# Will this change to a Trainium2 kernel pass its check?

The kernel runs 3 model parts in a row (falcon3, mt5d, qwen306) on the 8 cores of one Trainium2 chip. It is written with Tile and Bass and kept as a source tree under src/, which a build step joins into one file. The check builds it, runs it in the instruction-level simulator with the race detector on, and compares the outputs with a reference. The source before the change passes.

## The change

~~~diff
--- a/src/falcon3/wo.py
+++ b/src/falcon3/wo.py
@@ -47,5 +47,5 @@
 def send_squares(k):
     k.x.gather(k.f.ssq_all[:], k.f.ssq[:], "R p f -> S (R p) f")
 def send_residual(k):
-    k.x.scatter(k.f.x1_own[:], k.f.x1b[:], "R p S f -> S p R f", block=True)
+    k.x.scatter(k.f.x1_own[:], k.f.x1b[:], "R p S f -> S p R f")
 
--- a/src/mt5d/plan.py
+++ b/src/mt5d/plan.py
@@ -1,21 +1,21 @@
 from src.common.arena import BF16, F32
-from src.common.stages import F_ATT, F_DOWN, F_DOWN2, F_FFN, F_FFN2, F_FRONT, M_CO, M_CROSS, M_FFN, M_MID, M_OUT, M_QKV, M_SELF, Q_ATT, Q_QKV
+from src.common.stages import F_DOWN2, F_FFN, F_FFN2, M_CO, M_CROSS, M_FFN, M_MID, M_OUT, M_QKV, M_SELF, Q_ATT, Q_QKV
 class Plan:
     def __init__(self, a):
         self.w_in = {}
         D = a.region("D")
-        self.mem = D.take("m_mem", [128, 2, 768], BF16, (F_FRONT, F_ATT))
-        self.memT = D.take("m_memT", [128, 6, 160], BF16, (F_FRONT, F_ATT))
-        self.wck = D.take("m_wck", [128, 6, 384], BF16, (F_FRONT, F_ATT))
-        self.wcv = D.take("m_wcv", [128, 6, 384], BF16, (F_FRONT, F_ATT))
+        self.mem = D.take("m_mem", [128, 2, 768], BF16, (F_FFN, M_QKV))
+        self.memT = D.take("m_memT", [128, 6, 160], BF16, (F_FFN, M_QKV))
+        self.wck = D.take("m_wck", [128, 6, 384], BF16, (F_FFN, M_QKV))
+        self.wcv = D.take("m_wcv", [128, 6, 384], BF16, (F_FFN, M_QKV))
         X = a.region("X")
-        self.ck = X.take("m_ck", [128, 3, 160], BF16, (F_ATT, F_DOWN))
-        self.cv = X.take("m_cv", [128, 384], BF16, (F_ATT, F_DOWN))
-        self.cv2 = X.take("m_cv2", [32, 384], BF16, (F_ATT, F_DOWN))
-        D = a.region("D")
-        self.ck_all = D.take("m_ck_all", [128, 8, 480], BF16, (F_FFN, M_CROSS))
-        self.cv_all = D.take("m_cv_all", [128, 8, 384], BF16, (F_FFN, M_CROSS))
-        self.cv_tail = D.take("m_cv_tail", [128, 768], BF16, (F_FFN, M_CROSS))
+        self.ck = X.take("m_ck", [128, 3, 160], BF16, (M_QKV, M_SELF))
+        self.cv = X.take("m_cv", [128, 384], BF16, (M_QKV, M_SELF))
+        self.cv2 = X.take("m_cv2", [32, 384], BF16, (M_QKV, M_SELF))
+        C = a.region("C")
+        self.ck_all = C.take("m_ck_all", [128, 8, 480], BF16, (M_SELF, M_CROSS))
+        self.cv_all = C.take("m_cv_all", [128, 8, 384], BF16, (M_SELF, M_CROSS))
+        self.cv_tail = C.take("m_cv_tail", [128, 768], BF16, (M_SELF, M_CROSS))
         A = a.region("A")
         for n, last in (("wq", M_QKV), ("wk", M_QKV), ("wv", M_QKV), ("wo", M_MID), ("wcq", M_MID)):
             setattr(self, n, A.take("m_" + n, [128, 6, 768], BF16, (F_FFN, last)))
--- a/src/mt5d/qkv.py
+++ b/src/mt5d/qkv.py
@@ -40,7 +40,7 @@
     p = k.m
     k.x.gather(p.k_all[:], p.k[:].rearrange("p i n -> p (i n)"), "R p f -> S p R f")
     for u in range(2):
-        k.x.gather(p.v_all[u][:], p.v[12 * u:12 * u + 12, :], "R p f -> S (R p) f")
+        k.x.gather(p.v_all[u][:], p.v[12 * u:12 * u + 12, :], "R p f -> S (R p) f", block=u == 1)
 def query(k, name, bank, factor=None, sums=None):
     p = k.m
     w = getattr(p, name)
--- a/src/qwen306/plan.py
+++ b/src/qwen306/plan.py
@@ -6,12 +6,12 @@
         B = a.region("B1")
         self.v_past = B.take("q_v_past", [128, 16, 4, 128], BF16, (F_FFN2 + 1, Q_ATT))
         self.k_rows = B.take("q_k_rows", [128, 16, 4, 128], BF16, (F_FFN2 + 1, Q_QKV))
-        C = a.region("C")
-        self.kT = C.take("q_kT", [128, 16, 512], BF16, (M_SELF, Q_ATT))
-        self.gate = C.take("q_gate", [128, 8, 384], BF16, (M_SELF, Q_FFN))
-        self.up = C.take("q_up", [128, 8, 384], BF16, (M_SELF, Q_FFN))
-        self.sum1 = C.take("q_sum1", [128, 8, 128], BF16, (M_CO, Q_OUT))
-        self.sum2 = C.take("q_sum2", [128, 8, 128], BF16, (M_CO, Q_OUT))
+        self.kT = a.region("C", 16).take("q_kT", [128, 16, 512], BF16, (M_SELF, Q_ATT))
+        D = a.region("D")
+        self.gate = D.take("q_gate", [128, 8, 384], BF16, (M_SELF, Q_FFN))
+        self.up = D.take("q_up", [128, 8, 384], BF16, (M_SELF, Q_FFN))
+        self.sum1 = a.region("X").take("q_sum1", [128, 8, 128], BF16, (M_CO, Q_OUT))
+        self.sum2 = a.region("B0", 29.5).take("q_sum2", [128, 8, 128], BF16, (M_CO, Q_OUT))
         A = a.region("A")
         late = (M_SELF, Q_OUT)
         self.wq = A.take("q_wq", [128, 8, 256], BF16, late)
--- a/src/schedule.py
+++ b/src/schedule.py
@@ -23,8 +23,7 @@
         k.c.load_core(k)
         load.qkv(k)
         load.wo(k)
-        m_load.memory(k)
-        load.gate_up(k, 0, "gate")
+        load.gate_up(k, 0)
         k.c.make_rest(k)
         front.run(k, attention.start)
         front.own_x(k)
@@ -36,12 +35,7 @@
         attention.second(k)
     attention.send(k, 1)
     with Section(k):
-        memory.turn(k)
-        warm(k, 4, 4)
-        memory.project(k)
-        k.w.hold(warm(k, 4, 1))
-        load.gate_up(k, 0, "up")
-        warm(k, 4, 9)
+        warm(k, 4, 14)
     for t in range(2):
         with Section(k):
             wo.run(k, t)
@@ -61,6 +55,7 @@
             load.gate_up(k, group)
         load.down(k)
         m_load.first(k, "kvq")
+        m_load.memory(k)
         m_load.second(k)
         ffn.finish(k, lambda: tables(k, SILU))
         down.first(k)
@@ -84,10 +79,12 @@
     with Section(k):
         qkv.keys_values(k, factor)
     qkv.send(k)
-    memory.send(k)
     with Section(k):
         qkv.query(k, "wq", 4, factor)
-        warm(k, 7, 10)
+        memory.turn(k)
+        warm(k, 1, 2)
+        memory.project(k)
+    memory.send(k)
     with Section(k):
         m_attention.run(k)
         out.add_to_x(k, "wo", 7)
~~~

## Review

The change moves memory loading and projection later, moves tiles between regions C, D, X and B0, and shifts a block flag. src/schedule.py is the file in which the change moves the memory calls. In what order do the sections run before the change, from the first line to the 80th?

~~~text
$ cat -n src/schedule.py | sed -n '1,80p'
1	from src.common.consts import Consts
2	from src.common.exchange import Exchange
3	from src.common.kernel import Kernel
4	from src.common.lines import Section
5	from src.common.norms import Columns
6	from src.common.warm import warm
7	from src.falcon3 import attention, down, ffn, front, load, plan, reduce, wo
8	from src.mt5d import attention as m_attention, cross, ffn as m_ffn, load as m_load, memory, out, plan as m_plan, qkv, reduce as m_reduce
9	from src.qwen306 import attention as q_attention, cache, ffn as q_ffn, load as q_load, plan as q_plan, qkv as q_qkv
10	LN_EXP, SILU, GELU = "natural_log_exp_and_others", "silu_and_others", "gelu_apprx_tanh_and_others"
11	def tables(k, name):
12	    k.act.preload_act_table_set(name)
13	def falcon3(k):
14	    p = k.f
15	    with Section(k):
16	        tables(k, LN_EXP)
17	        k.rank = k.pe.partition_id()
18	        load.x(k)
19	        k.c.make(k)
20	        load.gain(k)
21	        load.turn_rows(k)
22	        k.c.load(k)
23	        k.c.load_core(k)
24	        load.qkv(k)
25	        load.wo(k)
26	        m_load.memory(k)
27	        load.gate_up(k, 0, "gate")
28	        k.c.make_rest(k)
29	        front.run(k, attention.start)
30	        front.own_x(k)
31	        warm(k, 7, 2)
32	        attention.first(k)
33	        k.section.uses("PVAG", *k.c.all)
34	    attention.send(k, 0)
35	    with Section(k):
36	        attention.second(k)
37	    attention.send(k, 1)
38	    with Section(k):
39	        memory.turn(k)
40	        warm(k, 4, 4)
41	        memory.project(k)
42	        k.w.hold(warm(k, 4, 1))
43	        load.gate_up(k, 0, "up")
44	        warm(k, 4, 9)
45	    for t in range(2):
46	        with Section(k):
47	            wo.run(k, t)
48	        wo.send(k, t)
49	    with Section(k):
50	        wo.squares(k)
51	        wo.residual(k)
52	        k.w.hold(warm(k, 4, 23))
53	        load.gate_up(k, 1)
54	    wo.send_squares(k)
55	    wo.send_residual(k)
56	    with Section(k):
57	        ffn.start(k, 0)
58	    with Section(k):
59	        ffn.start(k, 1)
60	        for group in (2, 3):
61	            load.gate_up(k, group)
62	        load.down(k)
63	        m_load.first(k, "kvq")
64	        m_load.second(k)
65	        ffn.finish(k, lambda: tables(k, SILU))
66	        down.first(k)
67	        down.product(k, (4, 5))
68	    down.send(k, 0)
69	def mt5d(k):
70	    p = k.m
71	    with Section(k):
72	        down.product(k, range(6, 13))
73	        k.w.hold(k.f.tile_in[9])
74	        m_load.third(k)
75	        q_load.keys(k, 0, 2)
76	    with Section(k):
77	        tables(k, LN_EXP)
78	        qkv.begin(k, reduce.add_up(k, 0, 4, k.V))
79	        qkv.mask(k)
80	        down.product(k, (13,))
~~~

Lines 26, 39 and 41 of src/schedule.py are among the calls that the change moves. How do lines 80 to 140 of src/schedule.py order the sections and sends that follow?

~~~text
$ cat -n src/schedule.py | sed -n '80,140p'
80	        down.product(k, (13,))
81	        factor = p.norm.factors(k.bank[5], p.small[0:32, 15:16])
82	        down.product(k, (14, 15))
83	        k.section.uses("VA", p.small)
84	    with Section(k):
85	        qkv.keys_values(k, factor)
86	    qkv.send(k)
87	    memory.send(k)
88	    with Section(k):
89	        qkv.query(k, "wq", 4, factor)
90	        warm(k, 7, 10)
91	    with Section(k):
92	        m_attention.run(k)
93	        out.add_to_x(k, "wo", 7)
94	        p.norm.begin(p.x[:], "mt5d_g_c", p.x_in, p.h)
95	        warm(k, 2, 3)
96	        qkv.query(k, "wcq", 1, sums=0)
97	        k.G.wait(p.q_in)
98	    down.send(k, 1)
99	    memory.tail(k)
100	    with Section(k):
101	        q_load.keys(k, 2, 8)
102	        q_load.front(k)
103	        cross.run(k)
104	        out.add_to_x(k, "wco", 1)
105	        p.norm.begin(p.x[:], "mt5d_g_m", p.x_in)
106	        p.norm.scaled(k.bank[2], p.hn[:], (3, 3))
107	        k.section.uses("V", p.hn)
108	    k.x.gather(p.h_all[:], p.hn[:].rearrange("p i n -> p (i n)"), "R p f -> S p R f")
109	    with Section(k):
110	        tables(k, GELU)
111	        reduce.add_up(k, 1, 4, k.A)
112	    with Section(k):
113	        k.w.hold_for(p.h_all)
114	        q_load.values(k, 0, 5)
115	        m_ffn.run(k)
116	    m_ffn.send(k)
117	def qwen306(k):
118	    p = k.q
119	    with Section(k):
120	        tables(k, LN_EXP)
121	        k.pool.memset(p.qrow[:], 0.0)
122	        k.pool.memset(p.sum2[:], 0.0)
123	        p.zeroed = k.G.up(k.pool.memset(p.qpad[:], 0.0))
124	        warm(k, 5, 2)
125	        k.turner.run(k, 16, (0, 1, 2, 3, 7))
126	        reduce.rows(k, (4, 6))
127	        k.section.uses("G", p.qpad, p.qrow, p.sum2)
128	    reduce.send(k)
129	    with Section(k):
130	        k.w.hold_sent(k.m.next)
131	        q_load.values(k, 5, 8)
132	        q_load.rest(k)
133	        q_qkv.take_x(k, 4)
134	        warm(k, 7, 4)
135	        q_qkv.turn(k, *q_qkv.project(k, 5))
136	        warm(k, 7, 5)
137	        full, s2 = q_attention.scores(k)
138	        done = q_attention.rows(k, full, s2)
139	        warm(k, 5, 7)
140	        q_attention.mixed(k, done)
~~~

A gather over bytes that the cores read before needs those reads to be done on every core. Where in src is block=True set, and where does each gather, scatter and to_first stand?

~~~text
$ grep -rnE 'block=|\.gather\(|\.scatter\(|to_first\(|collective|release|acquire' src
src/schedule.py:108:    k.x.gather(p.h_all[:], p.hn[:].rearrange("p i n -> p (i n)"), "R p f -> S p R f")
src/schedule.py:156:    k.x.to_first(p.sum2[:], lambda r: p.sum2[:, r, :], p.part[1][:])
src/qwen306/ffn.py:11:    k.x.gather(dst[:], src[:], "R p f -> S p R f")
src/common/exchange.py:13:        self.block = k.tc.collective(replica_groups=[list(range(8))], sems=sems, shared_outs=shared)
src/common/exchange.py:19:        self.cc.wait_inc(sem, inc, acquire=[dst], block_collective=block)
src/common/exchange.py:20:    def gather(self, dst, src, pattern, block=False):
src/common/exchange.py:22:    def scatter(self, dst, src, pattern, block=False):
src/common/exchange.py:24:    def to_first(self, dst, slot, src):
src/common/exchange.py:31:                self.cc.wait_inc(sem, sum(route(arm, r, 0).bit_count() for r in range(8)), acquire=[dst])
src/mt5d/reduce.py:20:    k.x.to_first(k.y1_all[:, :], lambda r: k.y1_all[24 * r:24 * r + 24, :], k.m.y1r[:])
src/mt5d/memory.py:36:    k.x.gather(p.ck_all[:], p.ck[:].rearrange("p m n -> p (m n)"), "R p f -> S p R f")
src/mt5d/memory.py:37:    k.x.gather(p.cv_all[:], p.cv[:], "R p f -> S p R f")
src/mt5d/memory.py:38:    k.x.gather(k.tail_all[:, :], p.cv2[:], "R p f -> S (R p) f")
src/mt5d/ffn.py:42:    k.x.gather(p.next_in[:], p.next[:].rearrange("p i n -> p (i n)"), "R p f -> S p R f")
src/mt5d/ffn.py:43:    k.x.scatter(p.part_in[:], p.part[:].rearrange("p s i n -> p s (i n)"), "R p S f -> S p R f")
src/mt5d/qkv.py:41:    k.x.gather(p.k_all[:], p.k[:].rearrange("p i n -> p (i n)"), "R p f -> S p R f")
src/mt5d/qkv.py:43:        k.x.gather(p.v_all[u][:], p.v[12 * u:12 * u + 12, :], "R p f -> S (R p) f")
src/falcon3/down.py:39:    k.x.scatter(k.f.part_in[i][:], k.f.part[i][:], "R p S f -> S p R f")
src/falcon3/reduce.py:28:    k.x.to_first(k.y0_all[:, :], lambda r: k.y0_all[32 * r:32 * r + 32, :], k.f.y0r[:])
src/falcon3/attention.py:57:    k.x.gather(k.f.mix_all[t][:], k.f.mix[t][:], "R p f -> S p R f")
src/falcon3/wo.py:46:    k.x.gather(k.f.x1_all[t][:], k.f.x1g[t][:], "R p f -> S p R f")
src/falcon3/wo.py:48:    k.x.gather(k.f.ssq_all[:], k.f.ssq[:], "R p f -> S (R p) f")
src/falcon3/wo.py:50:    k.x.scatter(k.f.x1_own[:], k.f.x1b[:], "R p S f -> S p R f", block=True)
~~~

The exchange file shows block_collective passed to wait_inc, whose meaning those lines did not show. Which files of the library define block_collective and the collective block itself?

~~~text
$ grep -rnE 'block_collective|def collective|def wait_inc|def remote_dma_broadcast_einops|class .*Collective' lib/concourse
(library or docs, not printed)
~~~

The change drops the only block=True, at src/falcon3/wo.py line 50, and sets it on the second v_all gather; the library search pointed to lib/concourse/tile.py lines 716 to 806. What does wait_inc itself do with block_collective?

~~~text
$ cat -n lib/concourse/tile.py | sed -n '700,779p'
(library or docs, not printed)
~~~

The change's memory plan shows m_ck_all and its companions going from D to C, and kT and gate moving as well. Which Falcon tiles lie in regions C, D, X and B0, and until which stage?

~~~text
$ cat -n src/falcon3/plan.py | sed -n '1,54p'
1	from src.common.arena import BF16, F32
2	from src.common.stages import F_ATT, F_DOWN, F_DOWN2, F_FFN, F_FFN2, F_FRONT, F_WO, F_WO2, M_QKV, M_SELF
3	EARLY = (F_FRONT, F_FRONT)
4	class Plan:
5	    def __init__(self, a):
6	        self.tile_in = {}
7	        self.ffn_in = {}
8	        A = a.region("A")
9	        self.x_rows = A.take("f_x_rows", [128, 2, 2048], BF16, EARLY)
10	        self.xT = A.take("f_xT", [128, 16, 256], BF16, EARLY)
11	        self.wq, self.wk, self.wv = (A.take(f"f_w{n}", [128, 16, 256], BF16, EARLY) for n in "qkv")
12	        self.wo = A.take("f_wo", [128, 16, 256], BF16, (F_FRONT, F_WO2))
13	        B = a.region("B0"), a.region("B1")
14	        self.gate, self.up = ([r.take(f"f_{n}{g}", [128, 4, 1024], BF16, (F_FRONT, F_FFN)) for g in range(4)] for r, n in zip(B, ("gate", "up")))
15	        self.down = a.region("C").take("f_down", [128, 8, 2048], BF16, (F_FRONT, M_QKV))
16	        E = a.region("E")
17	        self.mix_all = [E.take(f"f_mix_all{t}", [128, 8, 256], BF16, (F_ATT, F_WO2)) for t in range(2)]
18	        self.x1_all = [E.take(f"f_x1_all{t}", [128, 8, 256], BF16, (F_WO, F_FFN2)) for t in range(2)]
19	        self.x1_own = E.take("f_x1_own", [128, 8, 64], BF16, (F_WO2, M_SELF))
20	        self.ssq_all = E.take("f_ssq_all", [8, 256], F32, (F_WO, F_FFN))
21	        E = a.region("E", 0)
22	        self.part_in = [E.take(f"f_part_in{i}", [128, 8, n], BF16, (F_DOWN, M_SELF)) for i, n in enumerate((192, 320))]
23	        E = a.region("E", 8)
24	        self.part = [E.take(f"f_part{i}", [128, 8, n], BF16, (F_DOWN, M_SELF)) for i, n in enumerate((192, 320))]
25	        self.junk = a.region("E", 8).take("f_junk", [128, 2048], BF16, EARLY)
26	        S = a.region("S", 0, 8)
27	        self.q, self.k, self.v = (S.take(f"f_{n}", [128, 2, 256], BF16, (F_FRONT, F_ATT)) for n in "qkv")
28	        self.mix = [S.take(f"f_mix{t}", [128, 256], BF16, (F_ATT, F_WO2)) for t in range(2)]
29	        self.x_ownT = S.take("f_x_ownT", [128, 2, 256], BF16, (F_FRONT, F_WO2))
30	        self.rbc = S.take("f_rbc", [128, 256], F32, (F_FRONT, F_FFN2))
31	        self.small = S.take("f_small", [128, 16], F32, (F_FRONT, F_FFN))
32	        F = a.region("S", 8, 9)
33	        self.t1, self.t2 = (F.take(f"f_t{i}", [128, 2, 256], F32, EARLY) for i in (1, 2))
34	        self.cos, self.sin = (F.take(f"f_{n}", [128, 256], F32, EARLY) for n in ("cos", "sin"))
35	        self.cos_rows, self.sin_rows = (F.take(f"f_{n}_rows", [128, 2, 128], BF16, EARLY) for n in ("cos", "sin"))
36	        self.diag = F.take("f_diag", [128, 2, 128], F32, EARLY)
37	        self.gain, self.gain_raw = F.take("f_gain", [128, 16], F32, EARLY), F.take("f_gain_raw", [128, 16], BF16, EARLY)
38	        W = a.region("S", 8, 8)
39	        self.x1f = [W.take(f"f_x1f{t}", [128, 2, 128], F32, (F_WO, F_FFN)) for t in range(2)]
40	        self.x1g = [W.take(f"f_x1g{t}", [128, 256], BF16, (F_WO, F_FFN)) for t in range(2)]
41	        self.sq = [W.take(f"f_sq{t}", [128, 256], BF16, (F_WO, F_WO2)) for t in range(2)]
42	        self.x1b = W.take("f_x1b", [128, 8, 64], BF16, (F_WO, F_FFN))
43	        self.ssq = W.take("f_ssq", [1, 256], F32, (F_WO, F_FFN))
44	        self.diag2 = W.take("f_diag2", [128, 2, 128], F32, (F_WO, F_FFN))
45	        T = a.region("S", 17, 4)
46	        self.s = [T.take(f"f_s{t}", [128, 256], F32, (F_ATT, F_ATT)) for t in range(2)]
47	        self.p = [T.take(f"f_p{t}", [128, 256], BF16, (F_ATT, F_ATT)) for t in range(2)]
48	        self.pT = [T.take(f"f_pT{t}", [128, 2, 128], BF16, (F_ATT, F_ATT)) for t in range(2)]
49	        self.hid = a.region("S", 0).take("f_hid", [128, 8, 256], BF16, (F_FFN, M_QKV))
50	        self.act = [a.region("S", 4 + 3 * t).take(f"f_act{t}", [128, 256], F32, (F_FFN, F_FFN2)) for t in range(2)]
51	        self.glu = [a.region("S", 16 + 2 * t).take(f"f_glu{t}", [128, 2, 256], F32, (F_FFN, F_FFN2)) for t in range(2)]
52	        Y = a.region("S", 8, 5)
53	        self.y0T = Y.take("f_y0T", [128, 16, 32], BF16, (F_DOWN, M_SELF))
54	        self.y0r = Y.take("f_y0r", [32, 2048], BF16, (F_DOWN, M_SELF))
~~~

C's tenant f_down lives to M_QKV. The hazards are a remote overwrite of f_down and the lost wait at line 50 of src/falcon3/wo.py. The blocking flag moves to the last v_all gather, so what those sends depend on decides whether its arrival proves that f_down is no longer read. In src/mt5d/qkv.py, which banks, tiles and engines do begin, keys_values, send and query use?

~~~text
$ cat -n src/mt5d/qkv.py | sed -n '1,52p'
1	from src.common.kernel import ACT, ALU
2	from src.common.products import columns, plain
3	def begin(k, y0):
4	    p = k.m
5	    src = k.f.y0T[:, 0:6, :]
6	    p.norm.begin(src, "mt5d_g_a", y0, p.h)
7	    k.G.wait(y0)
8	    p.x_in = k.G.up(k.pool.tensor_copy(p.x[:], src))
9	    k.section.uses("AVG", k.f.y0T, p.x)
10	def mask(k):
11	    c = k.c
12	    k.dve.tensor_scalar(k.m.mask[:], c.key_at[:], c.core[:, 0:1], -1.0e30, ALU.is_gt, ALU.mult)
13	    k.section.uses("V", k.m.mask, c.key_at, c.core)
14	def factored(k, out, bank, full, factor):
15	    n = out.shape[2]
16	    k.V.wait(full, factor)
17	    b = k.bank[bank][:, 0:192].rearrange("p (i n) -> p i n", i=6)[:, :, 0:n]
18	    return k.V.up(k.dve.tensor_tensor(out, b, k.m.r[:, 0:n].unsqueeze(1).to_broadcast([128, 6, n]), ALU.mult))
19	def keys_values(k, factor):
20	    p = k.m
21	    k.P.wait(p.norm.ready, *p.w_in["wk"])
22	    keys = factored(k, p.k[:], 6, columns(k, k.bank[6], p.wk, p.h, 6, 6, 32, plain), factor)
23	    col = p.small[0:32, 15:16]
24	    for bank, lo, hi in ((7, 0, 512), (5, 512, 768)):
25	        b = k.bank[bank]
26	        k.P.wait(*p.w_in["wv"])
27	        for j in range(6):
28	            mm = k.pe.matmul(b[0:32, 0:hi - lo], p.h[:, j, :], p.wv[:, j, lo:hi], start=j == 0, stop=j == 5)
29	        full = k.P.up(mm)
30	        if bank == 7:
31	            k.V.wait(full, factor)
32	            k.V.up(k.dve.tensor_scalar(p.v[:, lo:hi], b[0:32, 0:hi - lo], col, None, ALU.mult))
33	        else:
34	            k.A.wait(full, factor)
35	            k.A.up(k.act.activation(p.v[:, lo:hi], b[0:32, 0:hi - lo], ACT.Copy, scale=col))
36	    k.section.uses("P", p.h, p.wk, p.wv)
37	    k.section.finish(keys, p.k)
38	    k.section.uses("VA", p.v, p.small, p.r, k.bank[5], k.bank[6], k.bank[7])
39	def send(k):
40	    p = k.m
41	    k.x.gather(p.k_all[:], p.k[:].rearrange("p i n -> p (i n)"), "R p f -> S p R f")
42	    for u in range(2):
43	        k.x.gather(p.v_all[u][:], p.v[12 * u:12 * u + 12, :], "R p f -> S (R p) f")
44	def query(k, name, bank, factor=None, sums=None):
45	    p = k.m
46	    w = getattr(p, name)
47	    if sums is not None:
48	        factor = p.norm.factors(k.bank[sums])
49	    k.P.wait(p.norm.ready, *p.w_in[name])
50	    p.q_in = factored(k, p.q[:], bank, columns(k, k.bank[bank], w, p.h, 6, 6, 32, plain), factor)
51	    k.section.uses("P", w, p.h)
52	    k.section.uses("V", p.q, p.r, k.bank[bank])
~~~

The plan's f_down in C is live to M_QKV and the new ck_all, cv_all and cv_tail lie on its first 15360 bytes (7680+6144+1536). In src/falcon3/down.py, which engine reads f_down, and in which order?

~~~text
$ cat -n src/falcon3/down.py | sed -n '1,39p'
1	from src.common.tokens import pairs
2	from src.falcon3.config import MT5
3	def move(k, i, b, full):
4	    p = k.f
5	    line, copy = (k.V, k.dve.tensor_copy) if i % 2 else (k.A, k.act.copy)
6	    line.wait(full)
7	    part, first = (p.part[0], 0) if i < MT5 else (p.part[1], MT5)
8	    for at, n in ((0, 24), (24, 8)):
9	        src = b[:, 8 * at:8 * at + 8 * n].rearrange("p (s n) -> p s n", s=8)
10	        to = 32 * (i - first) + at
11	        last = copy(part[:, :, to:to + n], src)
12	    p.bank_free[i % 4] = line.up(last)
13	    k.section.uses("VA", part)
14	def matmul(k, i, j):
15	    p = k.f
16	    k.P.wait(p.hid_in[j], p.down_in[j])
17	    return k.pe.matmul(k.bank[i % 4][:, 0:256], p.down[:, j, pairs(i)], p.hid[:, j, :], start=j == 0, stop=j == 7)
18	def first(k):
19	    p = k.f
20	    k.P.wait(*(p.bank_free[i] for i in range(4)))
21	    for j in range(8):
22	        for i in range(4):
23	            mm = matmul(k, i, j)
24	            if j == 7:
25	                move(k, i, k.bank[i], k.P.up(mm))
26	    k.section.uses("P", p.down)
27	def product(k, tiles):
28	    p = k.f
29	    for i in tiles:
30	        k.P.wait(p.bank_free[i % 4])
31	        for j in range(8):
32	            mm = matmul(k, i, j)
33	        p.tile_in[i] = k.P.up(mm)
34	        move(k, i, k.bank[i % 4], p.tile_in[i])
35	    k.section.uses("P", p.down, p.hid)
36	    for i in tiles:
37	        k.section.uses("V" if i % 2 else "A", k.bank[i % 4])
38	def send(k, i):
39	    k.x.scatter(k.f.part_in[i][:], k.f.part[i][:], "R p S f -> S p R f")
~~~

The change removes the blocking wait of send_residual. How do the lines of src/falcon3/wo.py write x1b, x1g and ssq?

~~~text
$ cat -n src/falcon3/wo.py | sed -n '1,50p'
1	from src.common.kernel import ACT, ALU
2	from src.common.tokens import pairs
3	SPREAD = ((0, 0, 120, 0, 0, 24), (0, 120, 8, 5, 0, 8), (1, 0, 16, 5, 8, 16), (1, 16, 48, 6, 0, 24), (1, 64, 64, 0, 24, 8))
4	def run(k, t):
5	    p, c = k.f, k.c
6	    b = k.bank[t]
7	    for m in range(2):
8	        for j in range(16):
9	            mm = k.pe.matmul(b[:, 128 * m:128 * m + 128], p.wo[:, j, pairs(m)], p.mix_all[t][:, j // 2, 128 * (j % 2):128 * (j % 2) + 128],
10	                             start=j == 0 and m == 0, stop=j == 15, skip_group_check=True)
11	    half = slice(128 * t, 128 * t + 128)
12	    k.V.wait(k.P.up(mm))
13	    p.x1_in = k.V.up(k.dve.tensor_tensor(p.x1f[t][:], b[:, 0:256].rearrange("p (m n) -> p m n", m=2), p.x_ownT[:, :, half], ALU.add))
14	    gain = c.col("falcon3_g_m").rearrange("p r m -> p (r m)").unsqueeze(2).to_broadcast([128, 2, 128])
15	    k.V.wait(p.x1_in)
16	    gained = k.V.up(k.dve.tensor_tensor(p.x1g[t][:].rearrange("p (m n) -> p m n", m=2), p.x1f[t][:], gain, ALU.mult))
17	    k.A.wait(p.x1_in)
18	    p.sq_in = k.A.up(k.act.activation(p.sq[t][:], p.x1f[t][:].rearrange("p m n -> p (m n)"), ACT.Square))
19	    k.section.finish(gained, p.x1g[t])
20	    k.section.uses("P", p.wo, p.mix_all[t])
21	    k.section.uses("VA", p.x1f[t], p.sq[t], p.x_ownT, c.cols)
22	    k.section.uses("V", b)
23	def squares(k):
24	    p = k.f
25	    b = k.bank[2]
26	    k.P.wait(p.sq_in)
27	    for t in range(2):
28	        for m in range(2):
29	            mm = k.pe.matmul(b[0:1, 128 * t:128 * t + 128], k.c.ones[:, 0:1], p.sq[t][:, 128 * m:128 * m + 128],
30	                             start=t == 0 and m == 0, stop=m == 1, skip_group_check=True)
31	    k.A.wait(k.P.up(mm))
32	    k.section.finish(k.A.up(k.act.copy(p.ssq[:], b[0:1, 0:256])), p.ssq)
33	    k.section.uses("P", *p.sq, k.c.ones)
34	    k.section.uses("A", b)
35	def residual(k):
36	    p = k.f
37	    dst = p.x1b[:].rearrange("p s (m n) -> p m s n", m=2)
38	    k.G.wait(p.x1_in)
39	    for t, lo, n, s, at, w in SPREAD:
40	        for m in range(2):
41	            src = p.x1f[t][:, m, lo:lo + n].rearrange("p (s n) -> p s n", n=w)
42	            last = k.pool.tensor_copy(dst[:, m, s:s + n // w, at:at + w], src)
43	    k.section.finish(k.G.up(last), p.x1b)
44	    k.section.uses("G", *p.x1f)
45	def send(k, t):
46	    k.x.gather(k.f.x1_all[t][:], k.f.x1g[t][:], "R p f -> S p R f")
47	def send_squares(k):
48	    k.x.gather(k.f.ssq_all[:], k.f.ssq[:], "R p f -> S (R p) f")
49	def send_residual(k):
50	    k.x.scatter(k.f.x1_own[:], k.f.x1b[:], "R p S f -> S p R f", block=True)
~~~

The gather of k depends on the sums of part_in[0], and x1_own loses its executed wait. In src/falcon3/reduce.py, which engines read part_in and x1_own?

~~~text
$ cat -n src/falcon3/reduce.py | sed -n '1,32p'
1	from src.common.arena import BF16
2	from src.common.products import added
3	from src.falcon3.config import MT5, OUT
4	def add_up(k, i, bank, line):
5	    p = k.f
6	    lo, hi = ((0, MT5), (MT5, OUT))[i]
7	    n, b = 32 * (hi - lo), k.bank[bank]
8	    x1 = p.x1_own[:].rearrange("p r f -> p (r f)")[:, 32 * lo:32 * hi]
9	    line.wait(added(k, b, lambda s: p.part_in[i][:, s, :], n, x1))
10	    copy = k.act.copy if line is k.A else k.dve.tensor_copy
11	    k.section.uses("P", p.part_in[i], p.x1_own, k.c.ident)
12	    k.section.uses("VA", p.y0T, b)
13	    return line.up(copy(p.y0T[:, lo:hi, :], b[:, 0:n].rearrange("p (i n) -> p i n", n=32)))
14	def rows(k, banks):
15	    p, c = k.f, k.c
16	    for h in range(2):
17	        b = k.bank[banks[h]].bitcast(BF16)
18	        for j in range(8):
19	            full = k.pe.transpose(b[0:32, 128 * j:128 * j + 128], p.y0T[:, 8 * h + j, :], c.ident[:])
20	        src = b[0:32, 0:1024].rearrange("p (c m n) -> p c m n", c=4, m=2)
21	        dst = p.y0r[:, 1024 * h:1024 * h + 1024].rearrange("p (c n m) -> p c m n", c=4, m=2)
22	        line, copy = (k.A, k.act.copy) if h else (k.V, k.dve.tensor_copy)
23	        line.wait(k.P.up(full))
24	        line.up(copy(dst, src))
25	    k.section.uses("P", p.y0T, c.ident)
26	    k.section.uses("VA", p.y0r, k.bank[banks[0]], k.bank[banks[1]])
27	def send(k):
28	    k.x.to_first(k.y0_all[:, :], lambda r: k.y0_all[32 * r:32 * r + 32, :], k.f.y0r[:])
29	def store(k):
30	    got = k.y0_all[:, :].rearrange("(r j) d -> r j d", r=8)
31	    k.sp.dma_start(out=k.outs[0][0:192, :].rearrange("(r j) d -> r j d", r=8), in_=got[:, 0:24, :], cond=k.is_first)
32	    k.sp.dma_start(out=k.outs[0][192:256, :].rearrange("(r j) d -> r j d", r=8), in_=got[:, 24:32, :], cond=k.is_first)
~~~

The removed wait also stood between x1 sends and the later sends of part_in over mix_all at the base of E. In src/falcon3/ffn.py, does hid depend on x1_all of both halves, so that the part sends prove that every mix_all reader is finished?

~~~text
$ cat -n src/falcon3/ffn.py | sed -n '1,66p'
1	from src.common import norms
2	from src.common.kernel import ACT, ALU
3	from src.falcon3.config import DIM
4	def factor_columns(k):
5	    p = k.f
6	    b = k.bank[7]
7	    for t in range(2):
8	        mm = k.pe.matmul(b[:, 256 + t:257 + t], p.ssq_all[:, 128 * t:128 * t + 128], k.c.ones_f[0:8, 0:1], start=True, stop=True)
9	    p.factors_in = norms.rsqrt(k, p.small[:, 12:14], b[:, 256:258], DIM, k.P.up(mm))
10	def factor_rows(k):
11	    p, rows = k.f, []
12	    for t in range(2):
13	        k.P.wait(*rows)
14	        rows.append(norms.across(k, p.rbc[:, 128 * t:128 * t + 128], p.small[:, 12 + t:13 + t], p.diag2, k.bank[7], t, p.factors_in))
15	    return rows
16	def gate_up(k, m, t, group):
17	    p = k.f
18	    for i, w in enumerate((p.gate[group], p.up[group])):
19	        out = k.bank[m][:, 256 * i + 128 * t:256 * i + 128 * t + 128]
20	        for j in range(4 * group, 4 * group + 4):
21	            mm = k.pe.matmul(out, w[:, j % 4, 128 * m:128 * m + 128], p.x1_all[t][:, j // 2, 128 * (j % 2):128 * (j % 2) + 128],
22	                             start=i == 0 and j == 0 and t == 0, stop=j == 15, skip_group_check=True)
23	    return mm
24	def unit(k, m, full):
25	    p = k.f
26	    g, act = p.glu[m % 2], p.act[m % 2]
27	    last = p.hid_in[m - 2] if m >= 2 else None
28	    k.V.wait(full, *p.rows, last)
29	    scaled = k.V.up(k.dve.tensor_tensor(g[:], k.bank[m][:].rearrange("p (i n) -> p i n", i=2),
30	                                        p.rbc[:].unsqueeze(1).to_broadcast([128, 2, 256]), ALU.mult))
31	    k.A.wait(scaled, last)
32	    p.bank_free[m] = scaled
33	    return k.A.up(k.act.activation(act[:], g[:, 0, :], ACT.Silu))
34	def close(k, m, act_in):
35	    p = k.f
36	    k.V.wait(act_in)
37	    return k.V.up(k.dve.tensor_tensor(p.hid[:, m, :], p.act[m % 2][:], p.glu[m % 2][:, 1, :], ALU.mult))
38	def start(k, t):
39	    p = k.f
40	    k.P.wait(*p.ffn_in[0])
41	    for m in range(7):
42	        mm = gate_up(k, m, t, 0)
43	    k.P.up(mm)
44	    k.section.uses("P", p.gate[0], p.up[0], p.x1_all[t], *k.bank[0:7])
45	def finish(k, behind):
46	    p, acts = k.f, []
47	    p.hid_in, p.bank_free = [], {}
48	    factor_columns(k)
49	    for group in (1, 2, 3):
50	        k.P.wait(*p.ffn_in[group])
51	        for m in range(8):
52	            if group == 1 and m == 7:
53	                p.rows = factor_rows(k)
54	                behind()
55	                k.P.wait(*p.rows)
56	                for t in range(2):
57	                    gate_up(k, 7, t, 0)
58	            gate_up(k, m, 0, group)
59	            mm = gate_up(k, m, 1, group)
60	            if group == 3:
61	                acts.append(unit(k, m, k.P.up(mm)))
62	                if m:
63	                    p.hid_in.append(close(k, m - 1, acts[m - 1]))
64	    p.hid_in.append(close(k, 7, acts[7]))
65	    k.section.uses("P", *p.gate, *p.up, *p.x1_all, p.ssq_all, p.diag2, p.hid, k.c.ones_f)
66	    k.section.uses("VA", p.small, p.rbc, *p.glu, *p.act, *k.bank, k.c.ident_f, k.c.eps)
~~~

The library search pointed to lib/concourse/tile.py lines 802 to 806 for how the plain and the blocking wait differ. Does the plain wait still give readers the arrival dependency, and does the blocking one stay ahead of later sends on Pool?

~~~text
$ cat -n lib/concourse/tile.py | sed -n '780,850p'
(library or docs, not printed)
~~~

lib/concourse/tile.py states that a wait_inc on one of the collective's own semaphores (not a kept one) executes nothing itself by default, while later accesses to its acquire= buffers, and some other instructions, wait for the arrivals; with block_collective=True Pool executes it, and later sends of the same collective are held until the count is reached; reduce.py declares P for part_in and x1_own, and ffn.py feeds hid from both x1_all halves. Open: Tile's tracking of section entries and x1_own arrivals was not read. Does the changed kernel pass the check?

## Verdict

1. The change loads memory later, projects it beside the query, places ck_all, cv_all and cv_tail in C instead of D, and moves the executed Pool wait from x1_own to the second v_all gather.
2. Before, that wait, behind memory.project, let peers overwrite D. Now peers overwrite f_down, whose span ends at M_QKV. This risk weighs most. src/schedule.py line 82 holds tiles 14 and 15; keys_values follows on P, and its V and A copies make v. The wait for every core's v (qkv.py 43) stands ahead of memory.send on Pool, so f_down is finished everywhere. This risk is closed.
3. Without the old wait, part_in over mix_all rests on data: wo.py sends x1_all after its matmul, ffn.py makes hid from both halves, and down.py makes part. This one is closed.
4. Bytes: C takes 7680+6144+1536=15360, below kT at 16384.
5. No v send needs ck, so the wait should not deadlock.
6. Open: Tile's entry waits and x1_own's plain wait were not read in full; other gathers use the same form. It is likely safe.

Forecast: passes.

## The check

~~~text
tile_stack_falcon3_mt5d_qwen306.py: 41 modules, 1729 lines
Relative error of output 0 in the simulator: 4.502e-03
Relative error of output 1 in the simulator: 7.207e-03
Relative error of output 2 in the simulator: 7.343e-03
1 passed
~~~

## What the pass rests on

The check printed 1 passed with relative errors 4.502e-03, 7.207e-03 and 7.343e-03, so the changed kernel passes. The safety argument rests most on the executed Pool wait at the second v_all gather in src/mt5d/qkv.py. With that flag alone removed, does the race detector report ck_all or cv_all arrivals against f_down reads?

The executed Pool wait on the second v_all gather holds each core's ck, cv and cv2 sends until every core has sent v, which each does behind its last f_down matmuls on P. Without it, a core's ck send depends on its own project and on part_in[0], which peers sent after tiles 0 to 5 of down. Peers may then still read f_down for tiles 6 to 15 while ck_all or cv_all lands on its bytes in C, so the race detector should report a race between a remote write and those reads.

~~~diff
--- a/src/mt5d/qkv.py
+++ b/src/mt5d/qkv.py
@@ -40,7 +40,7 @@
     p = k.m
     k.x.gather(p.k_all[:], p.k[:].rearrange("p i n -> p (i n)"), "R p f -> S p R f")
     for u in range(2):
-        k.x.gather(p.v_all[u][:], p.v[12 * u:12 * u + 12, :], "R p f -> S (R p) f", block=u == 1)
+        k.x.gather(p.v_all[u][:], p.v[12 * u:12 * u + 12, :], "R p f -> S (R p) f")
 def query(k, name, bank, factor=None, sums=None):
     p = k.m
     w = getattr(p, name)
~~~

A data race is likely: the build should succeed and the run should end with RaceCondition, naming a remote write into m_ck_all or m_cv_all against a PE read of f_down on another core.

~~~text
tile_stack_falcon3_mt5d_qwen306.py: 41 modules, 1729 lines
E   concourse.bass_interp.WorkerRaceCondition: Worker process crashed during simulation: 1 (exit code 1), 3 (exit code 1), 4 (exit code 1), 5 (exit code 1), 6 (exit code 1)
E   Worker 1 raised bass_rust.RaceCondition: Multi-core race on timed_kernel/m_ck_all_180: prior op issued by core 0, current op issued by core 3 (detected on core 0)
E   WRITE(timed_kernel/m_ck_all_180) without proper synchronization with prior op READ(timed_kernel/f_down_122) which is core 0 PE instruction #864, but this WRITE is only synchronized with core 0 PE instructions through #831.
E   Prior Instruction I-1661 :  PE Matmult wait:S[act]>=35 out=[dt.float32@bank2_set:[[512, 128], [1, 256]]] in=[dt.bfloat16@timed_kernel/f_hid_166_set:[[2048, 128], [1, 256]], dt.bfloat16@timed_kernel/f_down_122_set+1280:[[16384, 128], [2, 128]]] start_tensor_calc=True stop_tensor_calc=False tile_size=(128, 128) tile_position=(0, 0)  layer=timed_kernel
E   Current Instruction I-1963 :  PL RemoteDMABroadcastHostgenTriggerAnt wait:S[DMAHOSTGEN3_88]>=32 out=[dt.bfloat16@timed_kernel/m_ck_all_180_set:[[3840, 128], [1, 3840]]] in=[dt.bfloat16@timed_kernel/m_ck_177_set:[[480, 128], [1, 480]]] contiguous_bytes=960 remote_sem=123 remote_sem_name=collective_10_88 local_sem_update=SyncUpdate(sync_type='semaphore', id=138, ant_name='DMAHOSTGEN3_88', update_mode='sem-add-imm', update_value=16, update_reg=None) src_stride_d=0 src_stride_i=262144 src_stride_j=0 dst_stride_s=960 dst_stride_i=262144 dst_stride_j=0 dim_i=128 dim_j=1 dst_shared=False cce=0 cce_dtype=0 replica_group_size=8 port_peer_only=False  layer=timed_kernel
E   Prior READ AP: PhysicalAccessPattern(ap=[[16384, 128], [2, 128]], offset=1280, dtype=dt.bfloat16, dynamic_ap_info=None, memref='timed_kernel/f_down_122', memsetref='timed_kernel/f_down_122_set', shape_register=None, bass_ap=None)
E   Current WRITE AP: PhysicalAccessPattern(ap=[[3840, 128], [1, 480]], offset=1440, dtype=dt.bfloat16, dynamic_ap_info=None, memref='timed_kernel/m_ck_all_180', memsetref='timed_kernel/m_ck_all_180_set', shape_register=None, bass_ap=None)
E   Shadow view of prior READ:981
E   Shadow view of current WRITE:1252
E   Prior Instruction Traceback:
E     File "test_sim_stack_falcon3_mt5d_qwen306.py", line 1161, in test_tile_stack_falcon3_mt5d_qwen306
E       _rtest()
E     File "test_sim_stack_falcon3_mt5d_qwen306.py", line 867, in test_tile_stack_falcon3_mt5d_qwen306
E       _ret = tile_stack_falcon3_mt5d_qwen306_kernel(tc, ins, outs)
E     File "src/main.py:6, in tile_stack_falcon3_mt5d_qwen306_kernel
E       schedule__run(tc, ins, outs)
E     File "src/schedule.py:171, in schedule__run
E       schedule__mt5d(k)
E     File "src/schedule.py:67, in schedule__mt5d
E       falcon3_down__product(k, range(6, 13))
E     File "src/falcon3/down.py:32, in falcon3_down__product
E       mm = falcon3_down__matmul(k, i, j)
E     File "src/falcon3/down.py:17, in falcon3_down__matmul
E       return k.pe.matmul(k.bank[i % 4][:, 0:256], p.down[:, j, common_tokens__pairs(i)], p.hid[:, j, :], start=j == 0, stop=j == 7)
E   Current Instruction Traceback:
E     File "test_sim_stack_falcon3_mt5d_qwen306.py", line 1161, in test_tile_stack_falcon3_mt5d_qwen306
E       _rtest()
E     File "test_sim_stack_falcon3_mt5d_qwen306.py", line 867, in test_tile_stack_falcon3_mt5d_qwen306
E       _ret = tile_stack_falcon3_mt5d_qwen306_kernel(tc, ins, outs)
E     File "src/main.py:6, in tile_stack_falcon3_mt5d_qwen306_kernel
E       schedule__run(tc, ins, outs)
E     File "src/schedule.py:171, in schedule__run
E       schedule__mt5d(k)
E     File "src/schedule.py:87, in schedule__mt5d
E       mt5d_memory__send(k)
E     File "src/mt5d/memory.py:36, in mt5d_memory__send
E       k.x.gather(p.ck_all[:], p.ck[:].rearrange("p m n -> p (m n)"), "R p f -> S p R f")
E     File "src/common/exchange.py:21, in gather
E       self.send(dst, src, block, repeat=pattern)
E     File "src/common/exchange.py:18, in send
...
E       trigger = self.tc.nc.gpsimd.remote_dma_broadcast_einops(
E     File "concourse/bass.py", line 830, in remote_dma_broadcast_einops
E   (The other workers' errors are in this exception's `raised`, and on stderr.)
1 failed
~~~

## Why

In src/mt5d/qkv.py, block=True on the second v_all gather puts an executed Pool wait ahead of memory.send, whose m_ck_all now lies on f_down's bytes in region C. Each core's v comes from matmuls behind its last down.product on PE, so the v arrivals from all cores show that f_down has been read. With that flag alone removed, the run failed with RaceCondition: core 3's write to m_ck_all met core 0's PE read of f_down from down.product(range(6, 13)). The runs do not isolate the dropped flag on x1_own or the other moved tiles.

Before the change and in the version that passed, the m_ck_all sends stood behind an executed Pool wait on arrivals that each peer sent after its reads of the bytes to be overwritten; with the flag on the v_all gather removed, the changed kernel raced.

Read before the verdict: src/schedule.py:1-80, src/schedule.py:80-140, lib/concourse/tile.py:700-779, src/falcon3/plan.py:1-54, src/mt5d/qkv.py:1-52, src/falcon3/down.py:1-39, src/falcon3/wo.py:1-50, src/falcon3/reduce.py:1-32, src/falcon3/ffn.py:1-66, lib/concourse/tile.py:780-850.
